# Will this change to a Trainium2 kernel pass its check?

The kernel runs 3 model parts in a row (falcon, hunyuan, whisper) on the 8 cores of one Trainium2 chip. It is written with Tile and Bass and kept as a source tree under src/, which a build step joins into one file. The check builds it, runs it in the instruction-level simulator with the race detector on, and compares the outputs with a reference. The source before the change passes.

## The change

~~~diff
--- a/src/common/layout.py
+++ b/src/common/layout.py
@@ -48,7 +48,7 @@
     xot=(4, 5), mxt=(3, 7), acc=(0, 1, 2, 4, 5, 6),
     cacc=(0, 1), cs=(3, 4, 7, 3, 0, 1, 4, 7), css=(2,), ctp=(5,), cpv=(6,), m2t=(2,), coacc=(0, 1, 7),
     mean=(3,), var=(4,), gps=(6,), bps=(5,), xps=(6, 7),
-    up=(0, 1, 2, 3, 4, 5), dn=(6, 7, 6, 0, 1, 2) + (0, 1) * 4 + (0, 1, 3, 0),
+    up=(0, 1, 2, 3, 4, 5), dn=(6, 7, 6, 0, 1, 2) + (0, 1) * 4 + (0, 1, 3, 5),
 )
 WHISPER = dict(
     mem0=R1 + 16896, mem1=R1 + 19456, mem2=R1 + 22016,
--- a/src/whisper/plan.py
+++ b/src/whisper/plan.py
@@ -165,15 +165,16 @@
     down.finish(4)
     run("D50 D51")
     k.bg.settle()
-    keep_warm(k, 3, 6)
-    co_projection(k, lambda: run("D52"), lambda: keep_warm(k, 2, 3))
-    k.bg.settle()
-    down.send(5)
+    keep_warm(k, 4, 6)
+    co_projection(k, lambda: keep_warm(k, 3, 3), lambda: keep_warm(k, 2, 3))
     hold(k.nc.sync, k.X2[:])
     down.store(*range(5))
     final_residual(k)
     up_bias(k)
-    keep_warm(k, 4, 6)
+    run("D52")
+    k.bg.settle()
+    down.send(5)
+    keep_warm(k, 5, 6)
     mlp(k)
     exchange_partials(k)
     down.finish(5)
~~~

## Review

The diff moves D52, the settle and send(5) after final_residual and up_bias, and gives the last dn entry bank 5 in place of 0. This read is to show what src/whisper/plan.py runs before and after that place.

~~~text
$ cat -n src/whisper/plan.py | sed -n '100,179p'
100	    o_projection(k, lambda: run("T30 T31"), lambda: run("T40 K30"), lambda: run("K31"))
101	def to_cross_mix(k, down):
102	    bg, run = k.bg, k.bg.run
103	    down.send(4)
104	    bg.loads += up_weights(k)
105	    steps = down.steps(2)
106	    run("T41")
107	    fold_cq(k)
108	    run("M2 K40")
109	    swap_k(k, 0, 4)
110	    run("K41")
111	    spread_cq(k)
112	    steps.pop(0)()
113	    run("T50 T51")
114	    steps.pop(0)()
115	    run("v_bias K50 K51")
116	    steps.pop(0)()
117	    run("M4")
118	    bg.settle()
119	    swap_k(k, 4, 6)
120	    down.settle()
121	    now, k.later = down_weights(k)
122	    bg.loads += now
123	    cross_q(k, lambda: run("V00"))
124	    run("V01")
125	    swap_cq(k)
126	    cross_q_tiles(k)
127	    bg.settle()
128	    k.kv = "kv_late"
129	    k.res2 = residual(k, k.x1f, 5, 2, "res2", more=6)
130	    def value(f, load=True, swap=1):
131	        run(" ".join(unit for unit in ("V%d0" % f, "V%d1" % f) if unit in bg.units), load=load)
132	        bg.settle()
133	        if swap:
134	            swap_v(k, f + 1 - swap, f + 1)
135	    value(0, swap=0)
136	    value(1, swap=2)
137	    value(2)
138	    run("V30")
139	    cross_scores(k, 0)
140	    cross_max(k, 0)
141	    value(3)
142	    cross_qc_tile(k)
143	    cross_exp(k, 0)
144	    cross_scores(k, 1)
145	    cross_max(k, 1)
146	    cross_exp(k, 1)
147	    k.nc.scalar.preload_act_table_set("gelu_apprx_tanh_and_others")
148	    value(4, load=False)
149	    cross_transpose(k, 0, 0)
150	    cross_transpose(k, 0, 1)
151	    cross_norm(k, 0)
152	    value(5, load=False)
153	    cross_transpose(k, 1, 0)
154	    cross_transpose(k, 1, 1)
155	    cross_norm(k, 1)
156	    cross_mix(k, [(0, f) for f in range(6)] + [(1, f) for f in range(5)])
157	    cross_spread(k)
158	    cross_mix(k, [(1, 5)], last=True)
159	    cross_out(k)
160	    gather_cmix(k)
161	def to_output(k, down):
162	    run = k.bg.run
163	    k.bg.loads += k.later
164	    down.finish(3)
165	    down.finish(4)
166	    run("D50 D51")
167	    k.bg.settle()
168	    keep_warm(k, 3, 6)
169	    co_projection(k, lambda: run("D52"), lambda: keep_warm(k, 2, 3))
170	    k.bg.settle()
171	    down.send(5)
172	    hold(k.nc.sync, k.X2[:])
173	    down.store(*range(5))
174	    final_residual(k)
175	    up_bias(k)
176	    keep_warm(k, 4, 6)
177	    mlp(k)
178	    exchange_partials(k)
179	    down.finish(5)
~~~

The diff changes the last entry of dn in src/common/layout.py near line 51. This read is to show the whole layout: which banks the other tiles name and which SBUF addresses are given out.

~~~text
$ cat -n src/common/layout.py | sed -n '1,80p'
1	KB = 1024
2	END = 207 * KB + 512
3	SHARED = (209920, END)
4	FALCON = dict(
5	    w_up0=0, w_up1=16 * KB,
6	    x_late=0,
7	    h_in=16 * KB,
8	    w_o=32 * KB,
9	    mix_in=48 * KB,
10	    outbuf=32 * KB,
11	    own=76 * KB,
12	    h2=64 * KB,
13	    x2=80 * KB,
14	    mix_src=88 * KB,
15	    x=92 * KB, xn=100 * KB, h=108 * KB, w_qkv=124 * KB, v=148 * KB, ka=153 * KB, qa=161 * KB, pt=169 * KB,
16	    mix=181 * KB, junk=182 * KB,
17	    w_up2=92 * KB, w_up3=108 * KB, w_down1=124 * KB, w_down2=140 * KB, recv=156 * KB, part=168 * KB,
18	    rest=181 * KB,
19	)
20	FALCON_KEPT = [(189 * KB, SHARED[0])]
21	FALCON_BANKS = dict(acc=(0, 1), s0=(2,), s1=(3,), st=(4,), pv=(6, 7))
22	R4 = 0
23	R0 = R4 + 24640
24	R5 = R0 + 32768
25	E1 = R5 + 13824
26	R2 = E1 + 21440
27	R1 = R2 + 34144
28	R3 = R1 + 30976
29	E2 = R3 + 16896
30	E3 = E2 + 23904
31	HUNYUAN = dict(
32	    wmodA=156 * KB, wmodB=167 * KB, cond=180 * KB, silt=180 * KB + 352, sil=180 * KB + 384, part66=180 * KB + 416,
33	    mods=R2, bm01r=R2 + 11264, wqkv=R2 + 16896, bqkvr=R2 + 28512, hrows=R2 + 29920,
34	    bqkv=R2 - 1056, sq=R2 - 1568, ss=R2 - 1184, hT=R2, zn=R2 + 30048, z=R3 + 5632,
35	    w_o=R1, w_cq=R0, w_co=R2, qT=R4, kT=R4 + 3072, V=R4 + 6144, pt=R4 + 8288, mix=R4 + 22112,
36	    memx=R3, wckv=R5 + 8192,
37	    p=R4, cpt=R4 + 4096, mix2=R4 + 7168, mix2T=R4 + 9984, q2=R4 + 12096, x2b=R4 + 13632, csq=R4 + 15744,
38	    qc=R5, cT=R5 + 3072, x2rows=R5 + 5184, rall=R5 + 8000, x2tok=R5 + 11072, cAll=R3,
39	    w_up=R1, part=R1 + 16896, w_down=R0, hid=R0 + 22528,
40	    t4=R4, o=R4 + 5632, xb=R4 + 7168, u3=R4 + 17856, recv0=R1 + 25344, outg0=R1 + 28160, recv=R2, outg=R2 + 16896,
41	)
42	EARLY = [(E1, R2 - 1568), (E2, E3)]
43	HUNYUAN_KEPT = [(E3, SHARED[0])]
44	HUNYUAN_BANKS = dict(
45	    condT=(5,), modps=(6, 7), b01ps=(5,), bqkvps=(6,), turnh=(4,),
46	    tp=(4, 5, 6, 7),
47	    e=(0, 2),
48	    xot=(4, 5), mxt=(3, 7), acc=(0, 1, 2, 4, 5, 6),
49	    cacc=(0, 1), cs=(3, 4, 7, 3, 0, 1, 4, 7), css=(2,), ctp=(5,), cpv=(6,), m2t=(2,), coacc=(0, 1, 7),
50	    mean=(3,), var=(4,), gps=(6,), bps=(5,), xps=(6, 7),
51	    up=(0, 1, 2, 3, 4, 5), dn=(6, 7, 6, 0, 1, 2) + (0, 1) * 4 + (0, 1, 3, 0),
52	)
53	WHISPER = dict(
54	    mem0=R1 + 16896, mem1=R1 + 19456, mem2=R1 + 22016,
55	    memT=R1, w_coO=R0 + 22528, w_coC=R0 + 25088,
56	    P0=E1 + 17280, P1=E2,
57	)
58	WHISPER_EARLY = [(E1, R2), (E2, E3), (R4 + 9280, R4 + 17856)]
59	WHISPER_UP = [(E1 + 7680, E1 + 17280), (E2 + 17280, E2 + 19840), (E2 + 3200, E2 + 5760)]
60	WHISPER_DOWN = [(R2, R2 + 7680), (E2 + 5760, E2 + 10880)]
61	WHISPER_BESIDE = [(R3, E2), (R1 + 7680, R1 + 16896), (R5, R5 + 11072), (R4 + 17856, R0), (R0 + 31744, R5),
62	                  (R0 + 16896, R0 + 22528), (R2 + 16896, R2 + 19712)]
63	WHISPER_BEHIND = [(R1 + 16896, R1 + 25344)]
64	WHISPER_TAIL = [(R1, R1 + 7680)]
65	WHISPER_KEPT = WHISPER_BESIDE + WHISPER_BEHIND + WHISPER_TAIL
66	WHISPER_BANKS = dict(
67	    lnA=(5,), hT=(7, 5), b_qkv=(2,), xres=(3,), qk=(6,), v=(7,),
68	    qkT=(5,), qkcT=(7,), s=(6, 5, 7), sPT=(6,), smix=(5,),
69	    ahead=(2, 0, 1), memT=(0, 1), kv=(2, 3, 4), kv_late=(6, 7),
70	    x=(5, 6), gram=(7,),
71	    cqrows=(0,), cqgb=(5,), cq=(7,), cqT=(7,), cqcT=(5,),
72	    cs=(0, 3), PT=(0, 1, 3, 4), norm=(0,), co=(2,), coc=(5,),
73	    upgb=(4,), x2t=(7,), up=(0, 1, 2, 3, 4), dn=(7, 5, 0), ln3=(6,), red=(4,),
74	)
75	def _apart(what, spans):
76	    spans = sorted(spans)
77	    for (_, end), (start, _) in zip(spans, spans[1:]):
78	        assert end <= start, (what, end, start)
79	def _of(places, **sizes):
80	    return [(places[key], places[key] + size) for key, size in sizes.items()]
~~~

The diff names co_projection, final_residual, up_bias, keep_warm, mlp, exchange_partials, hold and settle. This search is to show which of them are defined in src/whisper, and where.

~~~text
$ grep -rnE 'def |^class ' src/whisper
src/whisper/cross_attn.py:10:def fold_cq(k):
src/whisper/cross_attn.py:23:def spread_cq(k):
src/whisper/cross_attn.py:31:def cross_q(k, meanwhile):
src/whisper/cross_attn.py:47:def swap_cq(k):
src/whisper/cross_attn.py:48:    def moves(par):
src/whisper/cross_attn.py:53:def cross_q_tiles(k):
src/whisper/cross_attn.py:64:def cross_qc_tile(k):
src/whisper/cross_attn.py:72:def cross_scores(k, j):
src/whisper/cross_attn.py:91:def cross_max(k, j):
src/whisper/cross_attn.py:96:def cross_exp(k, j):
src/whisper/cross_attn.py:104:def cross_transpose(k, j, g):
src/whisper/cross_attn.py:117:def cross_norm(k, j):
src/whisper/cross_attn.py:131:def cross_spread(k):
src/whisper/cross_attn.py:139:def cross_mix(k, tiles, last=False):
src/whisper/cross_attn.py:155:def cross_out(k):
src/whisper/cross_attn.py:162:def gather_cmix(k):
src/whisper/cross_attn.py:165:def co_projection(k, *fillers):
src/whisper/config.py:13:def input_shard_spec():
src/whisper/mlp.py:9:def up_bias(k):
src/whisper/mlp.py:14:def final_residual(k):
src/whisper/mlp.py:21:def mlp(k):
src/whisper/mlp.py:29:    def up(m):
src/whisper/mlp.py:35:    def center(m):
src/whisper/mlp.py:42:    def activate(m):
src/whisper/mlp.py:74:def down(k, dn):
src/whisper/mlp.py:78:    def add(b, m):
src/whisper/mlp.py:90:def exchange_partials(k):
src/whisper/mlp.py:94:def reduce_columns(k):
src/whisper/mlp.py:101:def settle_exit(k):
src/whisper/mlp.py:105:def gather_output(k):
src/whisper/project.py:9:def residual_columns(k):
src/whisper/project.py:16:def residual(k, res, bias, gain, name, more=None):
src/whisper/project.py:30:def o_projection(k, *fillers):
src/whisper/project.py:35:def project_columns(k, tiles, split, res, name, X, ST, waiting, meanwhile, between):
src/whisper/project.py:80:def gather_x(k, half, dst):
src/whisper/project.py:85:def token_sums(k, ST, name, ps):
src/whisper/project.py:90:def token_variance(k, st, eps):
src/whisper/project.py:97:def token_stats(k, ST, name, ps):
src/whisper/frames.py:8:def load_frames(k, fs):
src/whisper/frames.py:11:def load_ahead(k):
(112 lines in all)
~~~

plan.py lines 161 to 179 put D52, settle and send(5) ahead of hold, store and final_residual. layout.py gives the bank lists of HUNYUAN (lines 44 to 52) and WHISPER (66 to 74). What do final_residual, up_bias and mlp run, and on which banks?

~~~text
$ cat -n src/whisper/mlp.py | sed -n '1,80p'
1	from src.common.base import ALU, AXX, BF, F32
2	from src.common.evacuate import ACT, DVE, copy, gelu
3	from src.common.norms import rsqrt_pool
4	from src.common.ordering import hold, no_order, scoped
5	from src.common.tensor import accumulate, chain, turn
6	from src.whisper.config import CW, EPS, NK, NM, T
7	from src.whisper.project import token_sums, token_variance
8	@scoped
9	def up_bias(k):
10	    k.ups = [k.bank("up", [128, 2, T + 2], F32) for m in range(NM)]
11	    for m, ps in enumerate(k.ups):
12	        accumulate(k.nc, [(ps[:, 0, 0:2], k.b_up[:, m::NM], k.second[:], True, False)])
13	@scoped
14	def final_residual(k):
15	    nc = k.nc
16	    pt = k.bank("x2t", [T, 2, 80], F32)
17	    turn(nc, [(pt[:, m, :], k.x2f[:, m, :]) for m in range(2)], k.identf)
18	    k.res3 = k.keep("res3", [T, CW])
19	    copy(nc, DVE, k.res3[:].rearrange("t (q m) -> t m q", m=2), pt[:])
20	@scoped
21	def mlp(k):
22	    nc = k.nc
23	    dn = [k.bank("dn", [128, n, T], F32) for n in (5, 3, 2)]
24	    bc = k.keep("ln3_bc", [128, 2, T])
25	    dg = k.keep("ln3_dg", [T, 2, T], BF)
26	    k.hid = k.keep("hid", [128, NM, T], BF)
27	    pre = k.keep("pre", [128, NM, T])
28	    gb = k.keep("upGB", [128, NM, 2])
29	    def up(m):
30	        slots, ps = [], k.ups[m][:].rearrange("p h n -> p (h n)")
31	        for a in range(NK):
32	            out, x = (ps[:, 2 : T + 4], slice(128, 226)) if a % 2 else (ps[:, 0 : T + 2], slice(30, 128))
33	            slots.append((out, k.w_up.row(a)[:, m::NM], k.X2[:, a // 2, x], False, a == NK - 1))
34	        accumulate(nc, slots)
35	    def center(m):
36	        ps = k.ups[m]
37	        halves = ps[:, :, 0:2].rearrange("p h c -> p c h")
38	        nc.vector.tensor_reduce(out=gb[:, m, :], in_=halves, axis=AXX, op=ALU.add)
39	        nc.vector.scalar_tensor_tensor(
40	            out=pre[:, m, :], in0=bc[:, 0, :], scalar=gb[:, m, 0:1], in1=ps[:, 0, 2:], op0=ALU.mult, op1=ALU.add
41	        )
42	    def activate(m):
43	        eng = nc.gpsimd if m % 2 else nc.vector
44	        eng.tensor_tensor(out=pre[:, m, :], in0=pre[:, m, :], in1=bc[:, 1, :], op=ALU.mult)
45	        gelu(nc, k.hid[:, m, :], pre[:, m, :], gb[:, m, 1:2])
46	    up(0)
47	    sums = k.bank("ln3", [128, 2 + T], F32)
48	    tot, _ = token_sums(k, k.ST2, "ln3", sums[:T, 0:2])
49	    nc.tensor.matmul(sums[:, 2:], lhsT=k.means[:], rhs=k.ST2[:], start=True, stop=True)
50	    copy(nc, ACT, bc[:, 0, :], sums[:, 2:])
51	    up(1)
52	    var = token_variance(k, tot, EPS)
53	    rstd = k.keep("ln3_rstd", [T, 1])[:]
54	    rsqrt_pool(nc, rstd, var, k.minus_half)
55	    up(2)
56	    center(0)
57	    nc.vector.tensor_scalar(out=dg[:, 0, :], in0=k.ident[:T, :T], scalar1=rstd, scalar2=None, op0=ALU.mult)
58	    nc.vector.scalar_tensor_tensor(
59	        out=dg[:, 1, :], in0=k.ident[:T, :T], scalar=rstd, in1=dg[:, 0, :], op0=ALU.mult, op1=ALU.subtract
60	    )
61	    spread = k.bank("ln3", [128, T], F32)
62	    chain(nc, spread[:], [(k.ones[:T, 0:128], dg[:, n, :]) for n in range(2)])
63	    copy(nc, ACT, bc[:, 1, :], spread[:])
64	    up(3)
65	    center(1)
66	    activate(0)
67	    up(4)
68	    activate(1)
69	    for m in (2, 3, 4):
70	        center(m)
71	        activate(m)
72	    down(k, dn)
73	@scoped
74	def down(k, dn):
75	    nc = k.nc
76	    k.y3 = k.keep("y3", [128, NK, T], BF)
77	    parts = ((0, 5), (5, 8), (8, 10))
78	    def add(b, m):
79	        lo, hi = parts[b]
80	        row, hid = k.w_down.row(m), k.hid[:, m, :]
~~~

The definitions list puts co_projection at cross_attn.py line 165. What does it do with its fillers?

~~~text
$ cat -n src/whisper/cross_attn.py | sed -n '129,185p'
129	        nc.vector.tensor_scalar(out=k.c_RC[:], in0=k.tokC[:], scalar1=rl, scalar2=None, op0=ALU.mult)
130	@scoped
131	def cross_spread(k):
132	    nc = k.nc
133	    so = k.bank("norm", [128, T + TC], F32)
134	    chain(nc, so[:, 0:T], [(k.sel[:, j, :], k.c_R[:, j, :]) for j in range(2)])
135	    nc.tensor.matmul(so[:, T : T + TC], lhsT=k.ones[:120, 0:128], rhs=k.c_RC[:], start=True, stop=True)
136	    k.norm = k.keep("norm", [128, T + TC])
137	    copy(nc, ACT, k.norm[:], so[:])
138	@scoped
139	def cross_mix(k, tiles, last=False):
140	    nc = k.nc
141	    first = not hasattr(k, "oT")
142	    if first:
143	        k.oT = k.bank("co", [128, 2 * T], F32)
144	        k.oC = k.bank("coc", [128, TC], F32)
145	    for n, (g, f) in enumerate(tiles):
146	        kt = 6 * g + f
147	        fl = dict(start=first and n == 0, stop=last and n == len(tiles) - 1)
148	        if g == 0:
149	            o, c = k.vo[:, f, :], k.vn[:, f, 64:192]
150	        else:
151	            o, c = k.vr[:, f, 0:128], k.vr[:, f, 64:192]
152	        nc.tensor.matmul(k.oT[:], lhsT=o, rhs=k.PT[:, kt, 0 : 2 * T], **fl)
153	        nc.tensor.matmul(k.oC[:], lhsT=c, rhs=k.PT[:, kt, 2 * T : 240], **fl)
154	@scoped
155	def cross_out(k):
156	    nc = k.nc
157	    for h in range(2):
158	        p = slice(64 * h, 64 * h + 64)
159	        nc.vector.tensor_tensor(out=k.cmix[p, 0:T], in0=k.oT[p, T * h : T * h + T], in1=k.norm[p, 0:T], op=ALU.mult)
160	    nc.vector.tensor_tensor(out=k.cmix[64:128, T:], in0=k.oC[64:128, :], in1=k.norm[64:128, T : T + TC], op=ALU.mult)
161	@scoped
162	def gather_cmix(k):
163	    k.exchange.broadcast(k.CO[:], k.cmix[:], "local", repeat="R p t -> S p R t")
164	@scoped
165	def co_projection(k, *fillers):
166	    tiles = [(k.w_coO[:, r, :], k.CO[:, r, 0:T]) for r in range(NC)]
167	    tiles += [(k.w_coC[:, i, :], k.CO[:, 2 * i : 2 * i + 2, T:]) for i in range(4)]
168	    k.x2f = project_columns(k, tiles, NC, k.res2, "x2", k.X2[:, :, 32:224], k.ST2, lambda: None, *fillers)
~~~

The printed part of the Whisper definitions does not include keep_warm, hold, settle, send, finish or store of down. This search is to show where in src these and the bank lists dn are defined or read.

~~~text
$ grep -rnE 'def (keep_warm|hold|settle|send|finish|store|run|steps|bank|banks|ps|psum)\b|"dn"|\["?dn|\.dn\b|_BANKS' src
src/hunyuan/ffn.py:58:        d = k.bank("dn", [128, 512], F32)[:, 0:cols.stop - cols.start]
src/hunyuan/ffn.py:61:    def send(self, tt):
src/hunyuan/ffn.py:70:    def finish(self, tt):
src/hunyuan/ffn.py:73:    def steps(self, tt):
src/hunyuan/ffn.py:94:    def settle(self):
src/hunyuan/ffn.py:96:    def store(self, *tts):
src/hunyuan/ahead.py:57:    def run(name, steps, deps, prio):
src/hunyuan/ahead.py:96:    def store():
src/hunyuan/context.py:3:from src.common.layout import EARLY, HUNYUAN, HUNYUAN_BANKS, HUNYUAN_KEPT
src/hunyuan/context.py:7:        memory = Memory(program.arena, HUNYUAN, HUNYUAN_KEPT, HUNYUAN_BANKS, early=EARLY)
src/whisper/mlp.py:23:    dn = [k.bank("dn", [128, n, T], F32) for n in (5, 3, 2)]
src/whisper/context.py:4:from src.common.layout import WHISPER, WHISPER_BANKS, WHISPER_DOWN, WHISPER_EARLY, WHISPER_KEPT, WHISPER_UP
src/whisper/context.py:11:        memory = Memory(program.arena, WHISPER, WHISPER_KEPT, WHISPER_BANKS, **frames)
src/whisper/context.py:20:def keep_warm(k, n, bank):
src/schedule.py:13:def run(program):
src/common/evacuate.py:31:    def run(self, name, reads, parts):
src/common/handover.py:14:    def store(self, queue, out, first=0, count=NC, cut=slice(None)):
src/common/arena.py:15:    def bank(self, name, shape, dtype, bank):
src/common/arena.py:62:    def bank(self, key, shape, dtype, at=None, name=None):
src/common/layout.py:21:FALCON_BANKS = dict(acc=(0, 1), s0=(2,), s1=(3,), st=(4,), pv=(6, 7))
src/common/layout.py:44:HUNYUAN_BANKS = dict(
src/common/layout.py:66:WHISPER_BANKS = dict(
src/common/exchange.py:59:    def send(self, slot, plan, group=None, then=None, engines=()):
src/common/exchange.py:112:    def settle(self, name):
src/common/planner.py:51:    def send(self, name, emit, deps, prio, lag):
src/common/planner.py:53:    def settle(self, name, group, sent, us, prio):
src/common/planner.py:80:    def run(self):
src/common/planner.py:122:    def run(self, names, load=True):
src/common/planner.py:131:    def settle(self):
src/common/ordering.py:7:def hold(engine, ap):
src/common/ordering.py:10:    def run():
src/common/ordering.py:15:    def run(k, *args, **kw):
src/falcon/down.py:78:    def store(g):
src/falcon/context.py:5:from src.common.layout import FALCON, FALCON_BANKS, FALCON_KEPT
src/falcon/context.py:9:        super().__init__(program, "falcon", 0, Memory(program.arena, FALCON, FALCON_KEPT, FALCON_BANKS))
src/falcon/context.py:10:        self.plan = Planner(self.tc, self.exchange, {tag: len(banks) for tag, banks in FALCON_BANKS.items()})
src/falcon/qkv.py:37:        def run(engine):
src/falcon/ln1.py:102:        def send():
~~~

Down.chunk draws its bank from dn in turn, per ffn.py line 58; mlp.py draws dn, up, x2t and ln3. Which engine and SBUF memory do chunk and send use?

~~~text
$ cat -n src/hunyuan/ffn.py | sed -n '1,80p'
1	from src.common.base import ALU, AXX, BF, ENG, F32, block
2	from src.common.evacuate import ACT, copy, gelu
3	from src.common.ordering import hold, scoped, under
4	from src.common.tensor import accumulate
5	from src.common.topology import arms
6	from src.hunyuan.config import D, HALF, HT, KT, NT, SL
7	def alloc_ffn(k):
8	    k.hid = [k.at("hid", [128, 3, HT, 128], BF, plus=4608 * hf) for hf in range(2)]
9	    k.u3 = k.ring("u3", [128, 8, HALF], F32, 3)
10	    k.t4 = k.ring("t4", [128, 4, SL], F32, 2)
11	    k.o = k.ring("o", [128, SL], BF, NT)
12	@scoped
13	def prepare_up(k, k0, k1):
14	    nc = k.nc
15	    if k0 == 0:
16	        k.bps = k.bank("bps", [128, HT, 2], F32)
17	        k.bup = k.keep("bup", [128, HT])
18	    for kt in range(k0, k1):
19	        w, s, last = k.wup.row(kt), k.s3[:, kt, :], kt == KT - 1
20	        accumulate(nc, [(k.bps[:, ht, :], w[:, block(ht)], s, ht == 0 and kt == 0, last) for ht in range(HT)])
21	        nc.vector.tensor_scalar(k.wup.row(kt), k.wup.row(kt), k.modT[:, 2 * KT + kt:2 * KT + kt + 1], None, ALU.mult)
22	    if k1 == KT:
23	        nc.vector.tensor_reduce(k.bup[:], k.bps[:], AXX, ALU.add)
24	        nc.vector.tensor_tensor(k.bup[:], k.bup[:], k.vecT[:, k.vcol["b_up"]:k.vcol["b_up"] + HT], ALU.add)
25	def up_matmul(k, up, hf, ht, kts=None):
26	    k.wup.stationary(k.nc, up[:], lambda kt: k.cAll[hf][:, :, kt, :], block(ht), kts)
27	def up_finish(k, up, hf, ht):
28	    nc = k.nc
29	    u = k.u3.next()
30	    nc.vector.tensor_tensor(u[:], up[:], k.rall[:, :, HALF * hf:HALF * hf + HALF], ALU.mult)
31	    dst = k.hid[hf][:, :, ht, :].rearrange("p i (r j) -> p r i j", r=8)
32	    gelu(nc, dst, u[:].rearrange("p r (i j) -> p r i j", j=16), k.bup[:, ht:ht + 1])
33	@scoped
34	def up_first(k, meanwhile):
35	    ups = [k.bank("up", [128, 8, HALF], F32) for ht in range(HT)]
36	    for kt in range(KT):
37	        for ht in range(HT):
38	            up_matmul(k, ups[ht], 0, ht, [kt])
39	        if kt in meanwhile:
40	            meanwhile[kt]()
41	    for ht in range(HT):
42	        up_finish(k, ups[ht], 0, ht)
43	@scoped
44	def up_second(k, ht):
45	    up = k.bank("up", [128, 8, HALF], F32)
46	    up_matmul(k, up, 1, ht)
47	    up_finish(k, up, 1, ht)
48	class Down:
49	    def __init__(self, k):
50	        self.k, self.parts, self.ran = k, {}, lambda last: None
51	        self.units = {f"D{tt}{c}": (lambda tt=tt, c=c: self.chunk(tt, c)) for tt in range(NT) for c in range(3)}
52	    def chunk(self, tt, c):
53	        k, nc = self.k, self.k.nc
54	        if c == 0:
55	            key, plus = (("part", 0), ("part", 2816), ("part", 5632), ("recv", 0), ("recv0", 0), ("recv0", 0))[tt]
56	            self.parts[tt] = k.at(key, [128, D], BF, "part", plus=plus)
57	        part, cols = self.parts[tt], slice(512 * c, min(512 * c + 512, D))
58	        d = k.bank("dn", [128, 512], F32)[:, 0:cols.stop - cols.start]
59	        self.ran(k.wdn.moving(nc, d, lambda ht: k.hid[tt // 3][:, tt % 3, ht, :], cols))
60	        return lambda: copy(nc, ACT, part[:, cols], d)
61	    def send(self, tt):
62	        k, how = self.k, dict(rearrange="R p (S n) -> S p R n", sizes={"n": SL})
63	        with k.nc.named_scope(f"down_send{tt}"):
64	            k.exchange.broadcast(k.recv[tt][:], self.parts[tt][:], "down" if tt else "sent", **how)
65	    def tile(self, tt):
66	        with self.k.nc.named_scope(f"down_tile{tt}"):
67	            for c in range(3):
68	                self.chunk(tt, c)()
69	        self.send(tt)
70	    def finish(self, tt):
71	        for step in self.steps(tt):
72	            step()
73	    def steps(self, tt):
74	        k, nc = self.k, self.k.nc
75	        r, cell = k.recv[tt], {}
76	        def half():
77	            cell["t4"] = k.t4.next()
78	            nc.vector.tensor_tensor(cell["t4"][:], r[:, 0:4, :], r[:, 4:8, :], ALU.add)
79	            if tt:
80	                hold(nc.sync, r[:])
~~~

cross_attn.py line 168 hands both fillers to project_columns. At which points does project_columns call them, and which banks and sends are in flight there?

~~~text
$ cat -n src/whisper/project.py | sed -n '1,80p'
1	from src.common.base import ALU, BF, F32, NC
2	from src.common.evacuate import DVE, copy, scale, shift
3	from src.common.norms import rsqrt_act
4	from src.common.ordering import scoped
5	from src.common.tensor import accumulate, turn
6	from src.whisper.config import D, EPS, T
7	from src.whisper.vectors import own_columns
8	@scoped
9	def residual_columns(k):
10	    nc = k.nc
11	    pt = k.bank("xres", [80, 2, T], BF)
12	    turn(nc, [(pt[:, m, :], k.x[:, own_columns(k, m)]) for m in range(2)], k.ident)
13	    k.xb = k.keep("xb", [80, 2, T])
14	    return lambda: copy(nc, DVE, k.xb[:], pt[:])
15	@scoped
16	def residual(k, res, bias, gain, name, more=None):
17	    nc = k.nc
18	    scaled = k.keep(name + "_g", [80, 2, T])
19	    own = lambda m, i: k.own[:, m, i : i + 1]
20	    for m in range(2):
21	        shift(nc, DVE, res[:, m, :], res[:, m, :], own(m, bias))
22	        scale(nc, DVE, scaled[:, m, :], res[:, m, :], own(m, gain))
23	    final = res
24	    if more is not None:
25	        final = k.keep(name + "_f", [80, 2, T])
26	        for m in range(2):
27	            shift(nc, DVE, final[:, m, :], res[:, m, :], own(m, more))
28	    return res, scaled, k.own[:, :, gain], final
29	@scoped
30	def o_projection(k, *fillers):
31	    tiles = [(k.w_oO[:, r, :], k.MO[:, r, :]) for r in range(NC)]
32	    tiles += [(k.w_oC[:, q, :], k.MC[:, q, :]) for q in range(2)]
33	    X1 = k.X1[:].rearrange("p (a m) t -> p a (m t)", m=2)
34	    k.x1f = project_columns(k, tiles, NC, k.res1, "x1", X1, k.ST1, *fillers)
35	def project_columns(k, tiles, split, res, name, X, ST, waiting, meanwhile, between):
36	    nc = k.nc
37	    full_res, scaled, gain, final_res = res
38	    yps = [k.bank("x", [80, T], F32) for m in range(2)]
39	    half = k.keep(name + "h", [80, 2, T], BF)
40	    order = [(m, n) for m in range(2) for n in range(split)]
41	    order += [(m, n) for m in range(2) for n in range(split, len(tiles))]
42	    for m, n in order:
43	        if (m, n) == (0, split):
44	            waiting()
45	        w, act = tiles[n]
46	        out = yps[m][:] if len(act.shape) == 2 else yps[m][:].rearrange("q (r t) -> q r t", r=act.shape[1])
47	        nc.tensor.matmul(out, lhsT=w[:, m::2], rhs=act, start=n == 0, stop=n == len(tiles) - 1)
48	    for m in range(2):
49	        nc.vector.scalar_tensor_tensor(
50	            out=half[:, m, :], in0=yps[m][:], scalar=gain[:, m : m + 1], in1=scaled[:, m, :],
51	            op0=ALU.mult, op1=ALU.add,
52	        )
53	    gather_x(k, half, X)
54	    raw = k.keep(name + "r", [80, 2, T], BF)
55	    for m in range(2):
56	        nc.vector.tensor_tensor(out=raw[:, m, :], in0=yps[m][:], in1=full_res[:, m, :], op=ALU.add)
57	    meanwhile()
58	    gr = k.bank("gram", [T, T + 1], F32)
59	    for m in range(2):
60	        row, last = raw[:, m, :], m == 1
61	        accumulate(nc, [(gr[:, 0:T], row, row, m == 0, last), (gr[:, T : T + 1], row, k.ones[0:80, 0:1], False, last)])
62	    st = k.keep(name + "_st", [T, 2])
63	    junk = k.keep(name + "_junk", [T, T])
64	    nc.vector.scalar_tensor_tensor(
65	        out=junk[:], in0=gr[:, 0:T], scalar=1.0 / D, in1=k.identf[:T, :T], op0=ALU.mult, op1=ALU.mult,
66	        accum_out=st[:, 1:2],
67	    )
68	    nc.vector.tensor_scalar(out=st[:, 0:1], in0=gr[:, T : T + 1], scalar1=-1.0 / D, scalar2=None, op0=ALU.mult)
69	    between()
70	    turned = k.bank("gram", [2, T], F32)
71	    nc.tensor.matmul(turned[:], lhsT=st[:], rhs=k.identf[:T, :T], start=True, stop=True)
72	    rows = k.keep(name + "_rows", [2, T])
73	    copy(nc, DVE, rows[:], turned[:])
74	    k.exchange.broadcast(ST[:], rows[:], "local", repeat="R c t -> S (R c) t")
75	    k.mark[name + "s"] = k.exchange.cc.last_trigger
76	    full = k.keep(name + "f", [80, 2, T])
77	    for m in range(2):
78	        nc.vector.tensor_tensor(out=full[:, m, :], in0=yps[m][:], in1=final_res[:, m, :], op=ALU.add)
79	    return full
80	def gather_x(k, half, dst):
~~~

Hazards now: bank 5 for D52, which x (5, 6) and the second mlp dn (5) also name; the send order of slots. project.py lines 78 to 79 close the x banks before D52 in the new order. arena.py holds bank. How is a bank given from its list to one tensor and then to the next?

~~~text
$ cat -n src/common/arena.py | sed -n '1,80p'
1	from src.common.base import bytes_of
2	from src.common.layout import END
3	BANK = 2048
4	class Arena:
5	    def __init__(self, tc, stack):
6	        self.sbuf = stack.enter_context(tc.sbuf_pool(name="arena", bufs=1))
7	        self.psum = stack.enter_context(tc.psum_pool(name="banks", bufs=1))
8	        self.serial = 0
9	    def _name(self, name):
10	        self.serial += 1
11	        return f"{name}_{self.serial}"
12	    def tile(self, name, shape, dtype, offset):
13	        assert offset + bytes_of(shape, dtype) <= END, (name, shape, offset)
14	        return self.sbuf.tile(list(shape), dtype, name=self._name(name), offset=offset)
15	    def bank(self, name, shape, dtype, bank):
16	        return self.psum.tile(list(shape), dtype, name=self._name(name), offset=BANK * bank)
17	class Frame:
18	    def __init__(self, arena, spans):
19	        self.arena, self.spans = arena, [list(span) for span in spans]
20	    def take(self, size):
21	        for span in self.spans:
22	            if span[0] + size <= span[1]:
23	                span[0] += size
24	                return span[0] - size
25	        raise MemoryError(f"{size} bytes, left: {self.spans}")
26	    def tile(self, name, shape, dtype):
27	        return self.arena.tile(name, shape, dtype, self.take(bytes_of(shape, dtype)))
28	class Ring:
29	    def __init__(self, arena, name, shape, dtype, offset=0, n=1, banks=None):
30	        self.arena, self.name, self.shape, self.dtype = arena, name, shape, dtype
31	        self.offset, self.banks, self.turn = offset, banks, 0
32	        self.n = n if banks is None else len(banks)
33	    def next(self):
34	        k, self.turn = self.turn % self.n, self.turn + 1
35	        if self.banks is not None:
36	            return self.arena.bank(self.name, self.shape, self.dtype, self.banks[k])
37	        return self.arena.tile(self.name, self.shape, self.dtype, self.offset + k * bytes_of(self.shape, self.dtype))
38	class Turns:
39	    def __init__(self, tiles):
40	        self.tiles, self.turn = tiles, 0
41	    def next(self):
42	        self.turn += 1
43	        return self.tiles[(self.turn - 1) % len(self.tiles)]
44	class Memory:
45	    def __init__(self, arena, places, kept, banks, **frames):
46	        self.arena, self.places, self.banks = arena, places, banks
47	        self.kept = Frame(arena, kept)
48	        self.frames = {name: Frame(arena, spans) for name, spans in frames.items()}
49	        self.taken = dict.fromkeys(banks, 0)
50	    def at(self, key, shape, dtype, name=None, plus=0):
51	        return self.arena.tile(name or key, shape, dtype, self.places[key] + plus)
52	    def keep(self, name, shape, dtype, frame=None):
53	        return self.frame(frame).tile(name, shape, dtype)
54	    def frame(self, name):
55	        return self.kept if name is None else self.frames[name]
56	    def ring(self, key, shape, dtype, n=1, frame=None):
57	        if key in self.banks:
58	            return Ring(self.arena, key, shape, dtype, banks=self.banks[key])
59	        if key in self.places:
60	            return Ring(self.arena, key, shape, dtype, self.places[key], n)
61	        return Ring(self.arena, key, shape, dtype, self.frame(frame).take(n * bytes_of(shape, dtype)), n)
62	    def bank(self, key, shape, dtype, at=None, name=None):
63	        if at is None:
64	            banks = self.banks[key]
65	            at = banks[self.taken[key] % len(banks)]
66	            self.taken[key] += 1
67	        return self.arena.bank(name or key, shape, dtype, at)
~~~

The exchange order stays X2, ST2, send(5). exchange.py lines 59 and 112 define send and settle. Which semaphores and slots does a send of Down use?

~~~text
$ cat -n src/common/exchange.py | sed -n '1,80p'
1	from concourse import bass
2	from contextlib import ExitStack
3	from typing import NamedTuple, Sequence
4	from src.common.base import CHIP, NC
5	from src.common.topology import address_of, arms, mask_of, reaching
6	class Block(NamedTuple):
7	    tiles: list
8	    slots: int
9	class Move(NamedTuple):
10	    lanes: Sequence
11	    pieces: list
12	    @staticmethod
13	    def of(lanes, src, to):
14	        return Move(lanes, [(src, to)])
15	def arrivals(plan, rank):
16	    moves = [move for sender in range(NC) for move in plan(sender)]
17	    return sum(len(m.lanes) for m in moves if any(to == rank for _, dsts in m.pieces for to, _ in dsts))
18	class Group:
19	    def __init__(self, slot):
20	        self.slot, self.due, self.sources = slot, dict.fromkeys(range(NC), 0), {r: [] for r in range(NC)}
21	    def sent(self, rank, count, aps):
22	        self.due[rank] += count
23	        self.sources[rank] += aps
24	class Exchange:
25	    def __init__(self, tc, stack):
26	        self.tc, self.nc = tc, tc.nc
27	        self.cc = self.block = None
28	        stack.push(self._leave)
29	    def _leave(self, failed, *_):
30	        if failed is None:
31	            self.close()
32	    def open(self, block):
33	        self.close()
34	        self.block = ExitStack()
35	        opened = self.tc.collective(replica_groups=CHIP, sems=block.slots, shared_outs=[t[:] for t in block.tiles])
36	        self.cc = self.block.enter_context(opened)
37	        self.slots, self.groups = list(self.cc.sems), {}
38	    def close(self):
39	        if self.block is not None:
40	            for name in self.groups:
41	                self.settle(name)
42	            self.block.close()
43	        self.block = None
44	    def slot(self):
45	        return self.slots.pop(0)
46	    def _group(self, name):
47	        if name is None:
48	            return None, {}
49	        if name not in self.groups:
50	            self.groups[name] = Group(self.slot())
51	        return self.groups[name], dict(local_sem=self.groups[name].slot)
52	    def broadcast(self, out, src, group=None, alone=False, **pattern):
53	        slot = self.slot()
54	        group, local = self._group(group)
55	        count = self.cc.remote_dma_broadcast_einops(out, src, remote_sem=slot, **pattern, **local)
56	        for rank in range(NC) if group else ():
57	            group.sent(rank, self.nc.gpsimd.remote_dma_broadcast_local_sem_inc, [src])
58	        self.cc.wait_inc(slot, count, acquire=[out], block_collective=alone)
59	    def send(self, slot, plan, group=None, then=None, engines=()):
60	        group, local = self._group(group)
61	        seen = set()
62	        for arm, rank in arms(self.tc, *engines):
63	            taken, moves, sources = 0, [], []
64	            for lanes, pieces in plan(rank):
65	                mask = mask_of(lanes)
66	                assert not mask & taken, (rank, lanes)
67	                taken |= mask
68	                aimed = []
69	                for src, dsts in pieces:
70	                    to = [(dst, address_of(arm, core, lanes)) for core, dst in dsts]
71	                    aimed.append(([src], [bass.Dst(dst, rid=pa.rid, pnc=pa.pnc, write_sem=slot.sem) for dst, pa in to]))
72	                    sources.append(src)
73	                if len(aimed) == 1:
74	                    moves.append(bass.RemoteDMATransfer(dma_engine_mask=mask, srcs=aimed[0][0], dsts=aimed[0][1]))
75	                else:
76	                    how = dict(pieces=aimed, alu_op=bass.HOSTGEN_ALU_COPY)
77	                    moves.append(bass.RemoteDMATransfer(dma_engine_mask=mask, **how))
78	            if moves:
79	                self.cc.remote_dma_fused(moves, **local)
80	            if rank not in seen and group:
~~~

Bank 5 closes only if every dn draw before D52 is counted. Which lines of src run Down units or tile, so that D52 takes the eighteenth entry?

~~~text
$ grep -rnE 'D[0-5][0-2]|down\.(tile|chunk|send|finish|steps|settle|store)|\.tile\([0-9]\)|NT = |NT, ' src
src/hunyuan/config.py:4:NT = T // 128
src/hunyuan/plan.py:6:from src.hunyuan.config import D, E, H, HALF, HID, HT, KT, NT, OWN, SL
src/hunyuan/plan.py:52:    k.x2tok = k.at("x2tok", [128, NT, SL], BF)
src/hunyuan/plan.py:111:    down.tile(0)
src/hunyuan/plan.py:116:    down.finish(0)
src/hunyuan/attention.py:6:from src.hunyuan.config import E, NT, SL, T
src/hunyuan/attention.py:8:    k.pt = k.ring("pt", [128, NT, 384], BF, 3)
src/hunyuan/ffn.py:6:from src.hunyuan.config import D, HALF, HT, KT, NT, SL
src/hunyuan/ahead.py:6:from src.hunyuan.config import D, E, HALF, KT, M_TXT, NT, SL
src/hunyuan/ahead.py:80:    for t0 in range(0, NT, 2):
src/hunyuan/qkv.py:8:from src.hunyuan.config import D, E, KT, NT, SL, T
src/hunyuan/qkv.py:82:    k.V = k.at("V", [128, NT, 2, E + 1], BF)
src/hunyuan/oproj.py:8:from src.hunyuan.config import D, HALF, KT, NT, OWN
src/whisper/mlp.py:88:    k.drain.run("down", [k.hid, k.w_down.chunks[-1][0]], last)
src/whisper/plan.py:52:    down.tile(1)
src/whisper/plan.py:60:    run("D20 D21 D22")
src/whisper/plan.py:69:    down.send(2)
src/whisper/plan.py:73:    run("D30")
src/whisper/plan.py:77:    run("D31 D32")
src/whisper/plan.py:81:    down.send(3)
src/whisper/plan.py:87:    down.finish(1)
src/whisper/plan.py:88:    run("D40 D41")
src/whisper/plan.py:90:    run("D42")
src/whisper/plan.py:103:    down.send(4)
src/whisper/plan.py:105:    steps = down.steps(2)
src/whisper/plan.py:120:    down.settle()
src/whisper/plan.py:164:    down.finish(3)
src/whisper/plan.py:165:    down.finish(4)
src/whisper/plan.py:166:    run("D50 D51")
src/whisper/plan.py:169:    co_projection(k, lambda: run("D52"), lambda: keep_warm(k, 2, 3))
src/whisper/plan.py:171:    down.send(5)
src/whisper/plan.py:173:    down.store(*range(5))
src/whisper/plan.py:179:    down.finish(5)
src/whisper/plan.py:180:    down.store(5)
~~~

layout.py was read to line 80, where _apart asserts that spans do not overlap. Do w_down, hid and recv0, which D52 now needs for longer, stand apart from the kept spans?

~~~text
$ cat -n src/common/layout.py | sed -n '75,125p'
75	def _apart(what, spans):
76	    spans = sorted(spans)
77	    for (_, end), (start, _) in zip(spans, spans[1:]):
78	        assert end <= start, (what, end, start)
79	def _of(places, **sizes):
80	    return [(places[key], places[key] + size) for key, size in sizes.items()]
81	def check():
82	    for kept in (FALCON_KEPT, HUNYUAN_KEPT + EARLY, WHISPER_KEPT + WHISPER_EARLY, WHISPER_UP + WHISPER_DOWN):
83	        _apart("spans of a layer", kept + [SHARED])
84	    down = _of(FALCON, w_up0=32 * KB, outbuf=32 * KB, h2=12 * KB, own=3 * KB, x2=8 * KB, w_down1=32 * KB,
85	               recv=24 * KB, rest=8 * KB)
86	    first = _of(HUNYUAN, bm01r=5632, wqkv=11616, bqkvr=1056, hrows=192, bqkv=1056, sq=384, ss=128)
87	    _apart("hunyuan's first weights beside falcon's down phase", down + FALCON_KEPT + first + _of(HUNYUAN, part66=288, mods=2112))
88	    mods = _of(HUNYUAN, wmodA=11264, wmodB=11264, cond=352, silt=32, sil=32, part66=288)
89	    up = _of(FALCON, w_down1=16 * KB, w_down2=16 * KB, rest=8 * KB)
90	    _apart("hunyuan's modulation beside falcon's up phase", up + FALCON_KEPT + mods)
91	    x = [(FALCON["outbuf"], FALCON["outbuf"] + 24 * KB)]
92	    x.append((FALCON["outbuf"] + 24 * KB, FALCON["outbuf"] + 32 * KB))
93	    norm = _of(HUNYUAN, hT=16896, zn=4096, z=4224, memx=4096, w_o=30976, wckv=5632, qT=8288)
94	    first = [span for span in first if span[1] <= R2 + 29920]
95	    first = [span for span in first if span[0] >= R2 + 16896 or span[1] <= R2]
96	    _apart("hunyuan's x beside its first stages", x + norm + first + EARLY + HUNYUAN_KEPT)
97	    ffn = _of(HUNYUAN, w_up=16896, part=8448, w_down=16896, hid=9216, t4=6336, xb=2112, u3=4608,
98	              recv=33792, cAll=16896, rall=3072, x2tok=2112)
99	    _apart("whisper's first weights beside hunyuan's ffn", ffn + HUNYUAN_KEPT + WHISPER_EARLY)
100	    down = _of(HUNYUAN, part=8448, w_down=16896, hid=9216, t4=5632, o=2112, recv0=5632, recv=16896, x2tok=2112)
101	    down.append((R2 + 19712, R2 + 33792))
102	    down += _of(WHISPER, memT=7680)
103	    _apart("whisper's first stages beside hunyuan's down projection", down + HUNYUAN_KEPT + WHISPER_EARLY + WHISPER_BESIDE)
104	    late = _of(WHISPER, memT=7680, w_coO=2560, w_coC=1280) + WHISPER_DOWN[:1]
105	    late += _of(HUNYUAN, w_down=16896, t4=7744, recv0=5632)
106	    late += [(HUNYUAN["hid"] + 4608, HUNYUAN["hid"] + 9216), (R2 + 14080, R2 + 16896)]
107	    late += [(HUNYUAN["outg"] + 2816, HUNYUAN["outg"] + 16896)]
108	    _apart("whisper's x beside its own tiles", late + WHISPER_BESIDE + WHISPER_BEHIND + WHISPER_EARLY)
~~~

The last read of layout.py showed hunyuan's w_down, second hid half, recv0 and the recv[5] bytes listed apart from WHISPER_BESIDE and WHISPER_BEHIND (lines 104 to 108). How two tiles at one bank offset are ordered was not read. Does the changed kernel pass?

## Verdict

1. D52, its evacuation and send(5) move behind final_residual and up_bias. D52 moves from bank 0 to bank 5.
2. Banks: up_bias opens accumulations in banks 0 to 4 that mlp continues, so on bank 0 D52 would now meet one that is still open. The draws before D52 are D00 to D51, 17, so D52 takes entry 18, bank 5. The x tile there has its last read at project.py 78, before D52. mlp draws bank 5 again, after settle placed the ACT copy. Tile likely orders these accesses; its code for that was not read.
3. Filler bank 3: co_projection names banks 5, 6 and 7; up_bias opens bank 3 later. That closes filler bank 3.
4. SBUF: D52 needs hunyuan's w_down, hid[1] and recv0 for longer. layout.py 104 to 108 asserts them apart from WHISPER_BESIDE and WHISPER_BEHIND; WHISPER_TAIL, also in WHISPER_KEPT, is not in that assert, but its addresses (R1 to R1 + 7680) are apart from theirs. That closes SBUF.
5. Exchange: X2, then ST2, then send(5), in both versions, with exchange_partials and finish(5) after. The slots and counts stay.
6. The heaviest risk is bank 5, and it likely comes out ordered.

Forecast: passes.

## The check

~~~text
tile_stack_falcon_hunyuan_whisper.py: 52 modules, 3726 lines
Relative error of output 0 in the simulator: 4.741e-03
Relative error of output 1 in the simulator: 5.486e-03
Relative error of output 2 in the simulator: 7.072e-03
1 passed
~~~

## What the pass rests on

The changed kernel passed with the three relative errors printed. The order of two tiles at one bank stayed unread before the verdict. Which lines of lib/concourse/tile.py describe tiles with an offset, overlap and release, which decide what bank 0 would do to D52?

~~~text
$ grep -rnE 'overlap|offset=N|offset: int|still live|last user|later accesses' lib/concourse/tile.py
(library or docs, not printed)
~~~

Bank 0 would put D52's start=True over sums that up_bias opened and up(0) continues. Where in lib is an accumulating matmul on bytes of another tensor checked or reported?

~~~text
$ grep -rnE 'potentially conflicting|accumulat.*(uninit|pending|zero region|other tensor)' lib/concourse
(nothing)
~~~

The two searches in lib showed no line that settles how overlapping banks are released or how an accumulation onto foreign bytes is reported; both stay open. Does the changed order fail once D52 draws bank 0 again, while the first up sums are open there?

The last entry of dn in layout.py line 51 keeps D52 off the banks 0 to 4. up_bias has by then written two bias columns of ups[0] into bank 0 with start True and stop False, and up(0) in mlp continues them with start False. With bank 0, the matmuls of D52 should write over these columns, and up(0) should then add onto bytes of D52. The kernel should fail on a read of ups[0], where the bytes were last written through the dn tensor.

~~~diff
--- a/src/common/layout.py
+++ b/src/common/layout.py
@@ -48,7 +48,7 @@
     xot=(4, 5), mxt=(3, 7), acc=(0, 1, 2, 4, 5, 6),
     cacc=(0, 1), cs=(3, 4, 7, 3, 0, 1, 4, 7), css=(2,), ctp=(5,), cpv=(6,), m2t=(2,), coacc=(0, 1, 7),
     mean=(3,), var=(4,), gps=(6,), bps=(5,), xps=(6, 7),
-    up=(0, 1, 2, 3, 4, 5), dn=(6, 7, 6, 0, 1, 2) + (0, 1) * 4 + (0, 1, 3, 5),
+    up=(0, 1, 2, 3, 4, 5), dn=(6, 7, 6, 0, 1, 2) + (0, 1) * 4 + (0, 1, 3, 0),
 )
 WHISPER = dict(
     mem0=R1 + 16896, mem1=R1 + 19456, mem2=R1 + 22016,
~~~

Bad read: the check likely reports bytes of the first up tile in bank 0 as last written through the dn tile of D52. Should that check not see it, wrong values in the whisper output would follow.

~~~text
tile_stack_falcon_hunyuan_whisper.py: 52 modules, 3726 lines
E   concourse.bass_interp.DeadlockException: Deadlock detected!
E   Tile dn_944_20636 (needed by I-20637, InstMatmult from src/common/tensor.py:3) is waiting for a slot of tag 'offset=0 bytes=2048 bufs=1 align_bytes=32' of pool 'banks' (bufs=1); all of that tag's slots are held by up_939_20625.
E   If the tiles on a line above must be live at the same time, raise bufs= for their tag or give some of them another tag.
E   If tiles on the same bytes must be live at the same time, give one of them other bytes, for example with offset= or a larger ring window.
Core 0 deadlocked waiting for tile slot dn_944_20636 (space=PSUM, bytes=262144, tag=Some("offset=0 bytes=2048 bufs=1 align_bytes=32_banks_98")) in I-20637
(cores stuck: [0]; every core's waits and its program are in check.log)
1 failed
~~~

## Why

In src/common/layout.py the last entry of hunyuan's dn, set to 5 by the change, keeps D52 off banks 0 to 4, where up_bias has written up tiles that mlp uses after D52. By docs/trainium-docs/programming-models/02-tile.md, the first write to a tile placed by offset waits for the last use of tiles written earlier on its bytes. With the entry back at 0, Tile's scheduler deadlocked at the build: dn_944 waited for the slot at offset 0, held by up_939. The runs do not isolate the order on bank 5 or the later send(5).

The verdict was right; the try slipped where D52 was to write over the bias columns: it never got the slot.

D52 on bank 0 held when traced before up_bias and failed when traced between up_bias and mlp, where bank 5 held.

Read before the verdict: src/whisper/plan.py:100-179, src/common/layout.py:1-80, src/whisper/mlp.py:1-80, src/whisper/cross_attn.py:129-185, src/hunyuan/ffn.py:1-80, src/whisper/project.py:1-80, src/common/arena.py:1-80, src/common/exchange.py:1-80, src/common/layout.py:75-125.
